# Will this change to a Trainium2 kernel pass its check?

The kernel runs 3 model parts in a row (wan, longf, mobilellm) on the 8 cores of one Trainium2 chip. It is written with Tile and Bass and kept as a source tree under src/, which a build step joins into one file. The check builds it, runs it in the instruction-level simulator with the race detector on, and compares the outputs with a reference. The source before the change passes.

## The change

~~~diff
--- a/src/common/order.py
+++ b/src/common/order.py
@@ -5,10 +5,12 @@
 def chain(*stages):
     for s in stages:
         yield from s
-def first(n, stage):
-    for _ in range(n):
-        next(stage, None)
-        yield
+def play(*steps):
+    for stage, n in steps:
+        if n is None:
+            drain(stage)
+        for _ in range(n or 0):
+            next(stage, None)
 def along(main, *lanes):
     owed = [0.0] * len(lanes)
     for step, _ in enumerate(main):
--- a/src/common/residual.py
+++ b/src/common/residual.py
@@ -1,20 +1,22 @@
 LAG = 3
 def share_and_add(ctx, name, part_buf, recv_buf, chunks, product, finish, ahead, add):
-    net, lines, sent = ctx.net, ctx.net.pair_lines(chunks), []
+    net, lines, sent, late = ctx.net, ctx.net.pair_lines(chunks), [], None
+    def send(c, ps):
+        part, recv = ctx.arena.next(part_buf), ctx.arena.next(recv_buf)
+        finish(c, part, ps)
+        sent.append((recv, net.swap(f"{name}.{c}", recv, part, lines[c])))
+        ahead(c, part)
     def join(c):
         recv, t = sent[c]
         net.land(t, ctx.nc.vector)
         add(c, recv)
         net.retire(f"{name}.{c}", ctx.nc.vector)
-    for c in range(chunks):
-        part, recv = ctx.arena.next(part_buf), ctx.arena.next(recv_buf)
-        finish(c, part, product(c))
-        sent.append((recv, net.swap(f"{name}.{c}", recv, part, lines[c])))
-        ahead(c, part)
-        if c >= LAG:
-            join(c - LAG)
-        yield
-    for c in range(max(0, chunks - LAG), chunks):
-        join(c)
+    for c in range(chunks + 1 + LAG):
+        ps = product(c) if c < chunks else None
+        if late is not None:
+            send(c - 1, late)
+        late = ps
+        if c > LAG:
+            join(c - LAG - 1)
         yield
 
--- a/src/wan/attention.py
+++ b/src/wan/attention.py
@@ -27,7 +27,10 @@
         if j == 0:
             out[g] = ctx.banks.take(AV, (128, 4, 128), F32)
         accumulate(nc, out[g][:, j, :], [(v[:, 128 * i:128 * i + 128], pT[u][:, b, :]) for b, v in enumerate(values)])
+    def keep(u):
+        t, i = divmod(u, HEADS)
         if i in (3, 5):
-            nc.vector.tensor_add(mix[t][:, 4 * g:4 * g + j + 1, :], out[g][:, 0:j + 1, :], wide(vec.col("b_v", 4 * g, j + 1), 128))
-    yield from pipeline(2 * HEADS, (0, scores), (1, weights), (2, turn), (3, sums))
+            g, n = i // 4, i % 4 + 1
+            nc.vector.tensor_add(mix[t][:, 4 * g:4 * g + n, :], out[g][:, 0:n, :], wide(vec.col("b_v", 4 * g, n), 128))
+    yield from pipeline(2 * HEADS, (0, scores), (1, weights), (2, turn), (4, keep), (3, sums))
 
--- a/src/wan/cross.py
+++ b/src/wan/cross.py
@@ -4,26 +4,35 @@
 from src.common.tables import LN_EXP
 from src.common.types import ACT, ALU, AXIS, F32
 from src.common.vectors import wide
-from src.wan.config import KT
-from src.wan.proj import query_scale, row_sums
+from src.wan.config import HEADS, KT
+from src.wan.proj import query_scale
 S, TR, AV, ACC = (4, 5, 6, 7), (3,), (2,), (0, 1)
 def queries(ctx, t, xb, cq, stat, stat_in):
     nc, a, vec = ctx.nc, ctx.arena, ctx.vecs["wan"]
-    sq = a.next("csq")
-    for g, n in ((0, 4), (1, 2)):
-        ps = ctx.banks.take(ACC, (128, n, 128), F32)
+    sq, ps = a.next("csq"), {}
+    def products(g, n):
+        ps[g] = ctx.banks.take(ACC, (128, n, 128), F32)
         for j in range(n):
             i = 4 * g + j
             w = ctx.stream.get(f"w_cq.{i // 3}", shape=(12, 384))
             at = 128 * (i % 3)
-            accumulate(nc, ps[:, j, :], [(w[:, k, at:at + 128], xb[:, k, :]) for k in range(KT)])
-            if j == 1 and g == 0:
-                yield
+            accumulate(nc, ps[g][:, j, :], [(w[:, k, at:at + 128], xb[:, k, :]) for k in range(KT)])
+    def keep(g, n):
         rows = slice(4 * g, 4 * g + n)
-        nc.vector.tensor_add(cq[:, rows, :], ps[:], wide(vec.col("b_cq", 4 * g, n), 128))
+        nc.vector.tensor_add(cq[:, rows, :], ps[g][:], wide(vec.col("b_cq", 4 * g, n), 128))
         nc.scalar.activation(sq[:, rows, :], cq[:, rows, :], ACT.Square)
-        yield
-    ctx.sums[t] = row_sums(ctx, ACC, f"cq{t}", sq, stat, stat_in, [slice(0, 128)])
+    products(0, 4)
+    yield
+    products(1, 2)
+    keep(0, 4)
+    yield
+    keep(1, 2)
+    yield
+    ps = ctx.banks.take(ACC, (128, 1), F32)
+    accumulate(nc, ps[:], [(sq[:, i, :], ctx.consts.ones[:, 0:1]) for i in range(HEADS)])
+    yield
+    nc.vector.tensor_copy(stat[:], ps[:])
+    ctx.sums[t] = ctx.net.swap(f"cq{t}", stat_in, stat)
     yield
 def attend(ctx, t, cq, stat, stat_in, rc, mix):
     nc, a, vec = ctx.nc, ctx.arena, ctx.vecs["wan"]
@@ -32,9 +41,12 @@
         ps[u], st[u] = ctx.banks.take(S, (128, 2, 256), F32), a.next("st")
         for j in range(2):
             nc.tensor.matmul(ps[u][:, j, :], cq[:, 2 * u + j, :], ck[:, 2 * u + j, :], start=True, stop=True)
+    yield
+    for u in range(3):
         nc.vector.tensor_reduce(st[u][:, 0:2], ps[u][:], axis=AXIS.X, op=ALU.max, negate=True)
     yield
     query_scale(ctx, f"cq{t}", ctx.sums[t], stat, stat_in, rc)
+    yield
     def weights(u):
         p[u] = a.next("p")
         nc.vector.tensor_scalar(st[u][:, 2:4], st[u][:, 0:2], rc[:], None, op0=ALU.mult)
@@ -55,8 +67,9 @@
         for j in range(2):
             i = 2 * u + j
             accumulate(nc, out[g][:, i - 4 * g, :], [(cv[:, b, 128 * i:128 * i + 128], pT[u][:, 2 * j + b, :]) for b in range(2)])
+    def keep(u):
         if u:
-            n = 4 if u == 1 else 2
+            g, n = u // 2, 4 if u == 1 else 2
             nc.vector.tensor_add(mix[:, 4 * g:4 * g + n, :], out[g][:, 0:n, :], wide(vec.col("b_cv", 4 * g, n), 128))
-    yield from pipeline(3, (0, weights), (1, turn), (2, sums))
+    yield from pipeline(3, (0, weights), (1, turn), (3, keep), (2, sums))
 
--- a/src/wan/ffn.py
+++ b/src/wan/ffn.py
@@ -13,8 +13,8 @@
     h = a["h2T"]
     ps = ctx.banks.take((3,), (128, 128), F32)
     column_sums(ctx, ps[:], [xb[:, k, :] for k in range(KT)])
+    yield
     nc.scalar.mul(mean[:], ps[:], 1.0 / D)
-    yield
     for c in range(3):
         rows = slice(4 * c, 4 * c + 4)
         nc.vector.tensor_sub(cen[:, rows, :], res[:, rows, :], mean[:].unsqueeze(1).broadcast_to([128, 4, 128]))
@@ -22,6 +22,7 @@
     yield
     ps = ctx.banks.take((3,), (128, 128), F32)
     column_sums(ctx, ps[:], [sq[:, k, :] for k in range(KT)])
+    yield
     rsqrt(ctx, rstd[:], ps[:], D, EPS)
     yield
     for c in range(3):
@@ -29,7 +30,7 @@
         nc.vector.tensor_mul(cen[:, rows, :], cen[:, rows, :], rstd[:].unsqueeze(1).broadcast_to([128, 4, 128]))
         for k in range(4 * c, 4 * c + 4):
             nc.vector.tensor_scalar(h[:, t, k, :], cen[:, k, :], a["mod_plus"][:, 1, k:k + 1], mod(ctx, 3, k), op0=ALU.mult, op1=ALU.add)
-    yield
+        yield
 def up(ctx, tiles, t=None):
     nc, vec, hid, h = ctx.nc, ctx.vecs["wan"], ctx.arena["hid"], ctx.arena["h2T"]
     for m in tiles:
--- a/src/wan/layer.py
+++ b/src/wan/layer.py
@@ -1,4 +1,4 @@
-from src.common.order import along, chain, drain
+from src.common.order import drain, play
 from src.wan import attention, cross, ffn, ln1, mod, proj, reduce, source, start
 from src.wan.config import HEADS, T
 from src.wan.proj import TURN
@@ -8,8 +8,9 @@
     ctx.stream.ahead(3)
     start.source_vectors(ctx)
     start.vectors(ctx)
+    ctx.stream.ahead(4)
     start.memory_rows(ctx)
-    ctx.stream.ahead(6)
+    ctx.stream.ahead(3)
     start.more_vectors(ctx)
     fetch_more()
     ctx.consts.cast()
@@ -27,8 +28,6 @@
     sent = mod.post(ctx)
     start.products(ctx)
     start.source_products(ctx)
-    drain(start.memory(ctx), source.project(ctx))
-    ctx.source_sent = source.send(ctx)
     start.rotary(ctx)
     ln1.residual(ctx, 1, res[1])
     mod.land(ctx, sent)
@@ -67,6 +66,10 @@
     ctx.q_sums = proj.row_sums(ctx, TURN, "q", sq, a["qstat"], a["qstat_in"], [slice(0, 128), slice(128, 256)])
     ctx.arrivals = [*ctx.net.forward(ctx.k_sent), *ctx.net.forward(ctx.v_sent)]
     yield
+def source_positions(ctx):
+    yield from start.memory(ctx)
+    yield from source.project(ctx)
+    ctx.source_sent = source.send(ctx)
 def before_attention(ctx, res):
     proj.query_scale(ctx, "q", ctx.q_sums, ctx.arena["qstat"], ctx.arena["qstat_in"], ctx.arena["rq"])
     ctx.vecs["wan"].turn(TURN)
@@ -80,30 +83,32 @@
     a, net, nc = ctx.arena, ctx.net, ctx.nc
     ctx.k_in, ctx.v_in, ctx.sums = [a.next("k_in") for _ in range(3)], [a.next("v_in") for _ in range(3)], {}
     res = begin(ctx, fetch_more)
-    k = keys(ctx)
-    for _ in range(HEADS + 2):
-        next(k)
-    drain(along(values(ctx), (k, 0, 1)), queries(ctx))
-    drain(before_attention(ctx, res), prepare)
-    ctx.stream.hold(net, ctx.arrivals[-1])
+    k, v, pieces = keys(ctx), values(ctx), before_attention(ctx, res)
+    play((k, HEADS + 2), (v, 2), (k, None), (v, None), (queries(ctx), None), (source_positions(ctx), None), (pieces, None), (prepare, None))
     for t in ctx.arrivals:
         net.land(t, nc.tensor)
     k_tiles = [a["k_own"], *ctx.k_in]
     v_rows = [v[:, t, :] for v in (a["v_own"], *ctx.v_in) for t in range(2)]
     mix, xb, cq, stat, stat_in, rc = ([a.next(n) for _ in range(2)] for n in ("mixT", "xb", "cqT", "cstat", "cstat_in", "rc"))
+    look = attention.attend(ctx, k_tiles, v_rows, mix)
     out = [reduce.attention_out(ctx, t, "w_o", mix[t], res[t], xb[t], 2, "in_o") for t in range(2)]
     query = [cross.queries(ctx, t, xb[t], cq[t], stat[t], stat_in[t]) for t in range(2)]
-    drain(along(attention.attend(ctx, k_tiles, v_rows, mix), (out[0], 9, 1)))
+    play((look, 10), (out[0], 1), (look, 1), (out[0], 1), (look, 1), (out[0], 1), (look, 1), (out[0], 1), (look, 1),
+         (out[0], 1), (look, 1), (out[0], 1), (look, None), (out[0], 1), (query[0], 1))
     for name in ("k_near", "k_far", "k_hop", "v_near", "v_far", "v_hop"):
         net.retire(name, nc.tensor)
     mix2, xb2 = [a.next("mixT") for _ in range(2)], [a.next("xb") for _ in range(2)]
     seek = [cross.attend(ctx, t, cq[t], stat[t], stat_in[t], rc[t], mix2[t]) for t in range(2)]
     out2 = [reduce.attention_out(ctx, t, "w_co", mix2[t], res[t], xb2[t], None, "in_co") for t in range(2)]
-    drain(query[0], along(seek[0], (chain(reduce.add_bias(ctx, res[0], 2), out[1]), 0, 1)))
-    drain(along(out2[0], (chain(query[1], reduce.add_bias(ctx, res[1], 2)), 2, 1)))
-    drain(along(seek[1], (ffn.norm(ctx, 0, res[0], xb2[0]), 0, 1)))
-    drain(along(out2[1], (ffn.up(ctx, range(0, 9), 0), 2, 1.5)))
-    drain(along(ffn.norm(ctx, 1, res[1], xb2[1]), (reduce.add_bias(ctx, res[0], 1), 0, 1)), ffn.up(ctx, range(0, 9), 1),
-          reduce.add_bias(ctx, res[1], 1), ffn.up(ctx, range(9, 18)))
+    norm = [ffn.norm(ctx, t, res[t], xb2[t]) for t in range(2)]
+    play((query[0], 1), (out[1], 1), (query[0], 2), (out[1], 1), (query[0], 1), (out[1], 1), (seek[0], 1), (out[1], 1), (seek[0], 3),
+         (out[1], 1), (seek[0], 1), (out[1], 1), (seek[0], 1), (out[1], 1), (query[1], 1), (seek[0], 1), (query[1], 2), (seek[0], 1),
+         (reduce.add_bias(ctx, res[0], 2), None), (out2[0], 1), (query[1], 1), (out2[0], 1), (query[1], 1), (out2[0], 1), (seek[1], 1), (out2[0], 1),
+         (seek[1], 3), (out2[0], 1), (seek[1], 1), (out2[0], 1), (seek[1], 1), (out2[0], 1), (norm[0], 1), (seek[1], 1), (norm[0], 1),
+         (seek[1], 1), (reduce.add_bias(ctx, res[1], 2), None), (out2[1], 1), (norm[0], 2), (out2[1], 1), (norm[0], 1), (out2[1], 1), (norm[0], 1), (out2[1], 1),
+         (norm[0], 1))
+    up = [ffn.up(ctx, range(18), t) for t in range(2)]
+    play((up[0], 3), (out2[1], 1), (up[0], 1), (out2[1], 1), (up[0], 1), (out2[1], 1), (norm[1], 1), (up[0], 1), (norm[1], 1),
+         (reduce.add_bias(ctx, res[0], 1), None), (up[0], 1), (norm[1], 1), (up[0], 1), (norm[1], None), (up[0], None), (reduce.add_bias(ctx, res[1], 1), None), (up[1], None))
     drain(ffn.down(ctx, res, half_done))
 
--- a/src/wan/plan.py
+++ b/src/wan/plan.py
@@ -10,23 +10,23 @@
         Buf("b_vrows", (16, 128), BF16, s, s), Buf("b_vcols", (128, 16), F32, s, s),
         Buf("e_vrows", (24, 128), BF16, s, "w_mod"), Buf("e_vcols", (128, 24), F32, s, "w_q"),
         Buf("w_vrows", (96, 128), BF16, s, "w_mem"), Buf("w_vcols", (128, 96), F32, s, "w_down"),
-        Buf("s_vrows", (8, 128), BF16, s, "w_mod"), Buf("s_vcols", (128, 8), F32, s, "w_mod"),
-        Buf("bg", (128, 12), F32, s, "w_q"), Buf("gg", (128, 2), F32, s, "w_mod"), Buf("bg_source", (128, 2), F32, s, "w_mod"),
+        Buf("s_vrows", (8, 128), BF16, s, "w_mod"), Buf("s_vcols", (128, 8), F32, s, "w_mem"),
+        Buf("bg", (128, 12), F32, s, "w_q"), Buf("gg", (128, 2), F32, s, "w_mem"), Buf("bg_source", (128, 2), F32, s, "w_mem"),
         Buf("mod_own", (128, 9), F32, s, "w_mod"), Buf("mod_rows", (9, 128), F32, s, "w_mod"),
         Buf("mods_rows", (72, 128), F32, s, "w_mod"), Buf("mods", (128, 72), F32, s, "w_down"),
         Buf("mod_plus", (128, 2, KT), F32, s, "w_up"), Buf("mod_bias", (128, 3, KT), F32, s, "w_down"),
         Buf("x_rows", (128, 2, 1536), BF16, s, "w_mod"), Buf("n_rows", (128, 2, 1536), BF16, s, "w_mod"),
         Buf("bn", (128, 2, 3, 6), F32, s, s), Buf("mv", (128, 2, 2), F32, s, s),
         Buf("nT", (128, 2, KT, 128), BF16, s, "w_mod"),
-        Buf("mem_rows", (128, 2, 1536), BF16, s, "w_mod"), Buf("memT", (128, KT, MEM), BF16, s, "w_mod"),
-        Buf("ck_part", (128, 2, MEM), BF16, s, "w_q"), Buf("cv_part", (128, 2, 192), BF16, s, "w_q"),
-        Buf("ck_sq", (128, 2, MEM), BF16, s, "w_mod"), Buf("ck_sum", (1, MEM), F32, s, "w_q"), Buf("ck_sums", (8, MEM), F32, s, "w_mem"),
+        Buf("mem_rows", (128, 2, 1536), BF16, s, "w_mem"), Buf("memT", (128, KT, MEM), BF16, "w_q", "w_mem"),
+        Buf("ck_part", (128, 2, MEM), BF16, "w_mem", "w_mem"), Buf("cv_part", (128, 2, 192), BF16, "w_mem", "w_mem"),
+        Buf("ck_sq", (128, 2, MEM), BF16, "w_mem", "w_mem"), Buf("ck_sum", (1, MEM), F32, "w_mem", "w_mem"), Buf("ck_sums", (8, MEM), F32, s, "w_mem"),
         Buf("xres", (128, KT, 128), F32, s, "w_down", copies=2),
         Buf("hT", (128, 2, KT, 128), BF16, "w_mod", "w_q"),
         Buf("cs_rows", (128, 2, 2, 64), BF16, s, "w_mod"), Buf("cs_twice", (128, 2, 2, 128), BF16, s, "w_mod"),
         Buf("cosT", (128, T), F32, s, "w_q"), Buf("sinT", (128, T), F32, s, "w_q"),
-        Buf("xg", (128, 2, T), BF16, "w_kv", "w_mem", copies=3), Buf("sq", (128, 6, T), BF16, "w_kv", "w_mem", copies=2),
-        Buf("t1", (128, 2, T), F32, "w_kv", "w_mem", copies=2), Buf("t3", (128, 2, T), F32, "w_kv", "w_mem", copies=3),
+        Buf("xg", (128, 2, T), BF16, "w_kv", "w_q", copies=2), Buf("sq", (128, 6, T), BF16, "w_kv", "w_q"),
+        Buf("t1", (128, 2, T), F32, "w_kv", "w_q", copies=2), Buf("t3", (128, 2, T), F32, "w_kv", "w_kv", copies=3),
         Buf("kstat", (128, T), F32, "w_kv", "w_q"), Buf("kstat_in", (128, T), F32, s, "w_kv"),
         Buf("rk", (128, T), F32, "w_kv", "w_mem", copies=2),
         Buf("qstat", (128, 2), F32, s, "w_down"), Buf("qstat_in", (128, 2), F32, s, "w_down"), Buf("rq", (128, 2), F32, s, "w_down"),
@@ -60,11 +60,11 @@
         out.append(Load(f"{w}.{c}", ((0, 128, (12, n)), None, tall(ins["wan_" + w], slice(384 * c, 384 * c + n)))))
     for c in range(3):
         tall12("w_mod", c)
-    out.append(Load("w_ckv", ((0, 128, (12, 192)), None, tall(ins["wan_w_ck"], slice(0, 192))),
-                    ((12 * 192, 128, (12, 192)), None, tall(ins["wan_w_cv"], slice(0, 192)))))
     for w in ("w_k", "w_v", "w_q"):
         for c in range(2):
             tall12(w, c)
+    out.append(Load("w_ckv", ((0, 128, (12, 192)), None, tall(ins["wan_w_ck"], slice(0, 192))),
+                    ((12 * 192, 128, (12, 192)), None, tall(ins["wan_w_cv"], slice(0, 192)))))
     for w in ("w_o", "w_cq", "w_co"):
         for c in range(2):
             if w == "w_cq":
~~~

## Review

The diff moves the memory projection after the queries, reorders stream loads, shortens several buffer lifetimes and interleaves stages by hand. Beyond the diff, no line of src/ has been printed yet. Which files does src/ hold, so that the arena, stream, bank and network code can be located?

~~~text
$ wc -l src/*
    1 src/NAME
  206 src/build.py
   60 src/common/arena.py
   39 src/common/consts.py
   15 src/common/context.py
   99 src/common/exchange.py
    5 src/common/fetch.py
   16 src/common/layernorm.py
    6 src/common/matmul.py
   19 src/common/norms.py
   29 src/common/order.py
    7 src/common/rank0.py
   19 src/common/residual.py
   27 src/common/softmax.py
   43 src/common/stream.py
    9 src/common/tables.py
    9 src/common/transpose.py
    6 src/common/types.py
   28 src/common/vectors.py
   35 src/longf/attention.py
   10 src/longf/config.py
   21 src/longf/handover.py
   19 src/longf/layer.py
   19 src/longf/output.py
   36 src/longf/plan.py
   30 src/longf/qkv.py
    7 src/longf/specs.py
   24 src/longf/start.py
   49 src/longf/sublayer.py
   11 src/main.py
   35 src/mobilellm/attention.py
   10 src/mobilellm/config.py
   37 src/mobilellm/handover.py
   36 src/mobilellm/layer.py
   44 src/mobilellm/plan.py
   39 src/mobilellm/qkv.py
    6 src/mobilellm/specs.py
   24 src/mobilellm/start.py
   70 src/mobilellm/sublayer.py
   50 src/schedule.py
   32 src/wan/attention.py
   11 src/wan/config.py
   61 src/wan/cross.py
   78 src/wan/ffn.py
  108 src/wan/layer.py
   24 src/wan/ln1.py
   50 src/wan/mod.py
   19 src/wan/output.py
   81 src/wan/plan.py
   67 src/wan/proj.py
   33 src/wan/reduce.py
   52 src/wan/source.py
   12 src/wan/specs.py
   48 src/wan/start.py
 1931 total
~~~

The listing shows the arena in src/common/arena.py and the layer order in src/wan/layer.py. How does the arena place buffers, and what do the stage names in a Buf entry mean for its lifetime?

~~~text
$ cat -n src/common/arena.py | sed -n '1,60p'
1	from dataclasses import dataclass
2	from concourse import bass, mybir
3	BANK = 2048
4	LIMIT = 212_800
5	@dataclass(frozen=True)
6	class Buf:
7	    name: str
8	    shape: tuple
9	    dtype: object
10	    first: str
11	    last: str
12	    copies: int = 1
13	    @property
14	    def slot_bytes(self):
15	        n = 1
16	        for d in self.shape[1:]:
17	            n *= d
18	        return -(-n * mybir.dt.size(self.dtype) // 32) * 32
19	    @property
20	    def bytes(self):
21	        return self.slot_bytes * self.copies
22	def place(bufs, stages):
23	    at = {s: i for i, s in enumerate(stages)}
24	    span = {b.name: (at[b.first], at[b.last]) for b in bufs}
25	    placed = {}
26	    for b in sorted(bufs, key=lambda b: -b.bytes * (1 + span[b.name][1] - span[b.name][0])):
27	        lo, hi = span[b.name]
28	        assert lo <= hi, b.name
29	        taken = sorted((placed[o.name], placed[o.name] + o.bytes) for o in bufs
30	                       if o.name in placed and span[o.name][0] <= hi and lo <= span[o.name][1])
31	        off = 0
32	        for a, z in taken:
33	            if off + b.bytes <= a:
34	                break
35	            off = max(off, z)
36	        assert off + b.bytes <= LIMIT, f"SBUF plan: no room for {b.name}"
37	        placed[b.name] = off
38	    return placed
39	class Arena:
40	    def __init__(self, pool, bufs, stages):
41	        self.pool, self.bufs = pool, {b.name: b for b in bufs}
42	        assert len(self.bufs) == len(bufs), "two buffers of one name"
43	        self.offsets, self.made, self.turn = place(bufs, stages), {}, {}
44	    def __getitem__(self, name):
45	        if name not in self.made:
46	            self.made[name] = self.next(name)
47	        return self.made[name]
48	    def next(self, name):
49	        b = self.bufs[name]
50	        turn = self.turn[name] = self.turn.get(name, -1) + 1
51	        off = self.offsets[name] + b.slot_bytes * (turn % b.copies)
52	        return self.pool.tile(list(b.shape), b.dtype, name=f"{name}_{turn}", offset=off)
53	class Banks:
54	    def __init__(self, pool):
55	        self.pool, self.turn, self.count = pool, {}, 0
56	    def take(self, ring, shape, dtype):
57	        turn = self.turn[ring] = self.turn.get(ring, -1) + 1
58	        self.count += 1
59	        bank = ring[turn % len(ring)]
60	        return self.pool.tile(list(shape), dtype, name=f"ps{self.count}", offset=bank * BANK)
~~~

Lines 22 to 38 place buffers whose stage spans overlap apart, and line 52 gives each tile a fixed offset in one pool, so short spans permit sharing. Which buffers, stages and stream loads does src/wan/plan.py hold before the change?

~~~text
$ cat -n src/wan/plan.py | sed -n '1,80p'
1	from src.common.arena import Buf
2	from src.common.stream import Load, tall
3	from src.common.types import BF16, F32
4	from src.wan.config import FF_OWN, KT, MEM, T, UP_TILES
5	STAGES = ["w_start", "w_mod", "w_kv", "w_q", "w_mem", "w_att", "w_cross", "w_ln2", "w_up", "w_down", "w_out"]
6	def bufs():
7	    s = "w_start"
8	    return [
9	        Buf("cond_rows", (12, 128), BF16, s, s), Buf("condT", (128, 12), BF16, s, s),
10	        Buf("b_vrows", (16, 128), BF16, s, s), Buf("b_vcols", (128, 16), F32, s, s),
11	        Buf("e_vrows", (24, 128), BF16, s, "w_mod"), Buf("e_vcols", (128, 24), F32, s, "w_q"),
12	        Buf("w_vrows", (96, 128), BF16, s, "w_mem"), Buf("w_vcols", (128, 96), F32, s, "w_down"),
13	        Buf("s_vrows", (8, 128), BF16, s, "w_mod"), Buf("s_vcols", (128, 8), F32, s, "w_mod"),
14	        Buf("bg", (128, 12), F32, s, "w_q"), Buf("gg", (128, 2), F32, s, "w_mod"), Buf("bg_source", (128, 2), F32, s, "w_mod"),
15	        Buf("mod_own", (128, 9), F32, s, "w_mod"), Buf("mod_rows", (9, 128), F32, s, "w_mod"),
16	        Buf("mods_rows", (72, 128), F32, s, "w_mod"), Buf("mods", (128, 72), F32, s, "w_down"),
17	        Buf("mod_plus", (128, 2, KT), F32, s, "w_up"), Buf("mod_bias", (128, 3, KT), F32, s, "w_down"),
18	        Buf("x_rows", (128, 2, 1536), BF16, s, "w_mod"), Buf("n_rows", (128, 2, 1536), BF16, s, "w_mod"),
19	        Buf("bn", (128, 2, 3, 6), F32, s, s), Buf("mv", (128, 2, 2), F32, s, s),
20	        Buf("nT", (128, 2, KT, 128), BF16, s, "w_mod"),
21	        Buf("mem_rows", (128, 2, 1536), BF16, s, "w_mod"), Buf("memT", (128, KT, MEM), BF16, s, "w_mod"),
22	        Buf("ck_part", (128, 2, MEM), BF16, s, "w_q"), Buf("cv_part", (128, 2, 192), BF16, s, "w_q"),
23	        Buf("ck_sq", (128, 2, MEM), BF16, s, "w_mod"), Buf("ck_sum", (1, MEM), F32, s, "w_q"), Buf("ck_sums", (8, MEM), F32, s, "w_mem"),
24	        Buf("xres", (128, KT, 128), F32, s, "w_down", copies=2),
25	        Buf("hT", (128, 2, KT, 128), BF16, "w_mod", "w_q"),
26	        Buf("cs_rows", (128, 2, 2, 64), BF16, s, "w_mod"), Buf("cs_twice", (128, 2, 2, 128), BF16, s, "w_mod"),
27	        Buf("cosT", (128, T), F32, s, "w_q"), Buf("sinT", (128, T), F32, s, "w_q"),
28	        Buf("xg", (128, 2, T), BF16, "w_kv", "w_mem", copies=3), Buf("sq", (128, 6, T), BF16, "w_kv", "w_mem", copies=2),
29	        Buf("t1", (128, 2, T), F32, "w_kv", "w_mem", copies=2), Buf("t3", (128, 2, T), F32, "w_kv", "w_mem", copies=3),
30	        Buf("kstat", (128, T), F32, "w_kv", "w_q"), Buf("kstat_in", (128, T), F32, s, "w_kv"),
31	        Buf("rk", (128, T), F32, "w_kv", "w_mem", copies=2),
32	        Buf("qstat", (128, 2), F32, s, "w_down"), Buf("qstat_in", (128, 2), F32, s, "w_down"), Buf("rq", (128, 2), F32, s, "w_down"),
33	        Buf("ck", (128, 6, MEM), BF16, s, "w_ln2"), Buf("cv", (128, 2, 768), BF16, s, "w_ln2"),
34	        Buf("k_own", (128, 6, T), BF16, "w_kv", "w_att"), Buf("k_in", (128, 6, T), BF16, s, "w_att", copies=3),
35	        Buf("v_own", (128, 2, 768), BF16, "w_kv", "w_att"), Buf("v_in", (128, 2, 768), BF16, s, "w_att", copies=3),
36	        Buf("qT", (128, 6, T), BF16, "w_q", "w_att"),
37	        Buf("p", (128, 1024), BF16, "w_att", "w_ln2", copies=3),
38	        Buf("pT", (128, 8, 128), BF16, "w_att", "w_ln2", copies=2),
39	        Buf("st", (128, 8), F32, s, "w_down", copies=6),
40	        Buf("mixT", (128, 6, 128), BF16, "w_att", "w_up", copies=2),
41	        Buf("xa", (128, 4, 128), F32, "w_att", "w_up", copies=3),
42	        Buf("xb", (128, KT, 128), BF16, "w_att", "w_up", copies=2),
43	        Buf("part", (128, 4, 128), BF16, "w_att", "w_down", copies=6),
44	        Buf("in_o", (128, 4, 128), BF16, "w_q", "w_cross", copies=6),
45	        Buf("in_co", (128, 4, 128), BF16, "w_att", "w_up", copies=6),
46	        Buf("in_down", (128, 4, 128), BF16, "w_ln2", "w_down", copies=6),
47	        Buf("cqT", (128, 6, 128), BF16, "w_att", "w_ln2", copies=2), Buf("csq", (128, 6, 128), BF16, "w_att", "w_cross", copies=1),
48	        Buf("cstat", (128, 1), F32, s, "w_down", copies=2), Buf("cstat_in", (128, 1), F32, s, "w_down", copies=2),
49	        Buf("rc", (128, 1), F32, s, "w_down", copies=2),
50	        Buf("mean", (128, 128), F32, "w_ln2", "w_up", copies=2), Buf("rstd", (128, 128), F32, "w_ln2", "w_up", copies=2),
51	        Buf("cen", (128, KT, 128), BF16, "w_ln2", "w_up", copies=2), Buf("sq2", (128, KT, 128), BF16, "w_ln2", "w_up", copies=2),
52	        Buf("h2T", (128, 2, KT, 128), BF16, "w_ln2", "w_up"),
53	        Buf("hid", (128, UP_TILES, T), BF16, "w_up", "w_down"),
54	        Buf("x3T", (128, KT, T), BF16, "w_down", "w_out"), Buf("x3b", (128, 8, 6, 32), BF16, "w_down", "l_qkv"),
55	        Buf("y_rows", (128, 2, 1536), BF16, "w_out", "m_out"),
56	    ]
57	def loads(ins):
58	    out = []
59	    def tall12(w, c, n=384):
60	        out.append(Load(f"{w}.{c}", ((0, 128, (12, n)), None, tall(ins["wan_" + w], slice(384 * c, 384 * c + n)))))
61	    for c in range(3):
62	        tall12("w_mod", c)
63	    out.append(Load("w_ckv", ((0, 128, (12, 192)), None, tall(ins["wan_w_ck"], slice(0, 192))),
64	                    ((12 * 192, 128, (12, 192)), None, tall(ins["wan_w_cv"], slice(0, 192)))))
65	    for w in ("w_k", "w_v", "w_q"):
66	        for c in range(2):
67	            tall12(w, c)
68	    for w in ("w_o", "w_cq", "w_co"):
69	        for c in range(2):
70	            if w == "w_cq":
71	                tall12(w, c)
72	            else:
73	                out.append(Load(f"{w}.{c}", ((0, 128, (6, 768)), None, tall(ins["wan_" + w], slice(768 * c, 768 * c + 768)))))
74	    for c in range(6):
75	        tall12("w_up", c, min(384, FF_OWN - 384 * c))
76	    down = ins["wan_w_down"]
77	    for c in range(6):
78	        cols = slice(256 * c, 256 * c + 256)
79	        out.append(Load(f"w_down.{c}", ((0, 128, (17, 256)), None, tall(down[0:17 * 128, :], cols)),
80	                        ((17 * 256, 64, (256,)), None, down[17 * 128:FF_OWN, cols])))
~~~

Hazards so far: PSUM banks whose kept products now outlive other takes, source buffers now living until w_mem, and in_o, whose span no longer overlaps that of t3, so that the two may share bytes. Which bank rings and which buffers do the product, finish, ahead and add functions of reduce.py use?

~~~text
$ cat -n src/wan/reduce.py | sed -n '1,33p'
1	from src.common.matmul import accumulate
2	from src.common.residual import share_and_add
3	from src.common.types import F32
4	from src.common.vectors import wide
5	from src.wan.mod import mod
6	ACC = (0, 1)
7	def attention_out(ctx, t, weight, mix, res, xb, scale, recv):
8	    nc, xa = ctx.nc, {}
9	    def product(c):
10	        ps = ctx.banks.take(ACC, (128, 4, 128), F32)
11	        for j in range(4):
12	            m = 4 * c + j
13	            w, at = ctx.stream.get(f"{weight}.{m // 6}", shape=(6, 768)), 128 * (m % 6)
14	            accumulate(nc, ps[:, j, :], [(w[:, i, at:at + 128], mix[:, i, :]) for i in range(6)])
15	        return ps
16	    def finish(c, part, ps):
17	        if scale is None:
18	            nc.scalar.copy(part[:], ps[:])
19	        else:
20	            nc.vector.tensor_mul(part[:], ps[:], wide(mod(ctx, scale, 4 * c, 4), 128))
21	    def ahead(c, part):
22	        xa[c] = ctx.arena.next("xa")
23	        nc.gpsimd.tensor_add(xa[c][:], res[:, 4 * c:4 * c + 4, :], part[:])
24	    def add(c, got):
25	        nc.vector.tensor_add(xb[:, 4 * c:4 * c + 4, :], xa[c][:], got[:])
26	        nc.gpsimd.tensor_add(res[:, 4 * c:4 * c + 4, :], xa[c][:], got[:])
27	    yield from share_and_add(ctx, f"{weight}{t}", "part", recv, 3, product, finish, ahead, add)
28	def add_bias(ctx, res, row):
29	    nc, bias = ctx.nc, ctx.arena["mod_bias"]
30	    for c in range(3):
31	        rows = res[:, 4 * c:4 * c + 4, :]
32	        nc.gpsimd.tensor_add(rows, rows, wide(bias[:, row, 4 * c:4 * c + 4], 128))
33	    yield
~~~

The cross change delays several reads of PSUM behind a yield. Which rings, buffers and engines does the unchanged part of src/wan/cross.py use in queries and attend?

~~~text
$ cat -n src/wan/cross.py | sed -n '1,61p'
1	from src.common.matmul import accumulate
2	from src.common.order import pipeline
3	from src.common.softmax import flip
4	from src.common.tables import LN_EXP
5	from src.common.types import ACT, ALU, AXIS, F32
6	from src.common.vectors import wide
7	from src.wan.config import KT
8	from src.wan.proj import query_scale, row_sums
9	S, TR, AV, ACC = (4, 5, 6, 7), (3,), (2,), (0, 1)
10	def queries(ctx, t, xb, cq, stat, stat_in):
11	    nc, a, vec = ctx.nc, ctx.arena, ctx.vecs["wan"]
12	    sq = a.next("csq")
13	    for g, n in ((0, 4), (1, 2)):
14	        ps = ctx.banks.take(ACC, (128, n, 128), F32)
15	        for j in range(n):
16	            i = 4 * g + j
17	            w = ctx.stream.get(f"w_cq.{i // 3}", shape=(12, 384))
18	            at = 128 * (i % 3)
19	            accumulate(nc, ps[:, j, :], [(w[:, k, at:at + 128], xb[:, k, :]) for k in range(KT)])
20	            if j == 1 and g == 0:
21	                yield
22	        rows = slice(4 * g, 4 * g + n)
23	        nc.vector.tensor_add(cq[:, rows, :], ps[:], wide(vec.col("b_cq", 4 * g, n), 128))
24	        nc.scalar.activation(sq[:, rows, :], cq[:, rows, :], ACT.Square)
25	        yield
26	    ctx.sums[t] = row_sums(ctx, ACC, f"cq{t}", sq, stat, stat_in, [slice(0, 128)])
27	    yield
28	def attend(ctx, t, cq, stat, stat_in, rc, mix):
29	    nc, a, vec = ctx.nc, ctx.arena, ctx.vecs["wan"]
30	    ck, cv, ps, p, pT, st, out = a["ck"], a["cv"], {}, {}, {}, {}, {}
31	    for u in range(3):
32	        ps[u], st[u] = ctx.banks.take(S, (128, 2, 256), F32), a.next("st")
33	        for j in range(2):
34	            nc.tensor.matmul(ps[u][:, j, :], cq[:, 2 * u + j, :], ck[:, 2 * u + j, :], start=True, stop=True)
35	        nc.vector.tensor_reduce(st[u][:, 0:2], ps[u][:], axis=AXIS.X, op=ALU.max, negate=True)
36	    yield
37	    query_scale(ctx, f"cq{t}", ctx.sums[t], stat, stat_in, rc)
38	    def weights(u):
39	        p[u] = a.next("p")
40	        nc.vector.tensor_scalar(st[u][:, 2:4], st[u][:, 0:2], rc[:], None, op0=ALU.mult)
41	        ctx.tables.use(LN_EXP)
42	        for j in range(2):
43	            nc.scalar.activation(p[u][:, 256 * j:256 * j + 256], ps[u][:, j, :], ACT.Exp, bias=st[u][:, 2 + j:3 + j], scale=rc[:], accum_out=st[u][:, 4 + j:5 + j])
44	    def turn(u):
45	        nc.vector.reciprocal(st[u][:, 6:8], st[u][:, 4:6])
46	        for j in range(2):
47	            part = p[u][:, 256 * j:256 * j + 256]
48	            nc.vector.tensor_scalar(part, part, st[u][:, 6 + j:7 + j], None, op0=ALU.mult)
49	        pT[u] = a.next("pT")
50	        flip(ctx, TR, p[u][:, 0:512], [(128 * b, 128) for b in range(4)], pT[u][:, 0:4, :], nc.vector.tensor_copy)
51	    def sums(u):
52	        g = u // 2
53	        if u != 1:
54	            out[g] = ctx.banks.take(AV, (128, 4, 128), F32)
55	        for j in range(2):
56	            i = 2 * u + j
57	            accumulate(nc, out[g][:, i - 4 * g, :], [(cv[:, b, 128 * i:128 * i + 128], pT[u][:, 2 * j + b, :]) for b in range(2)])
58	        if u:
59	            n = 4 if u == 1 else 2
60	            nc.vector.tensor_add(mix[:, 4 * g:4 * g + n, :], out[g][:, 0:n, :], wide(vec.col("b_cv", 4 * g, n), 128))
61	    yield from pipeline(3, (0, weights), (1, turn), (2, sums))
~~~

The plays count steps by hand, so the definition of pipeline decides which step holds which stage. In what order does pipeline run its stages, and how do drain and along advance, as printed from order.py?

~~~text
$ grep -rnE '.*' src/common/order.py
1:def drain(*stages):
2:    for s in stages:
3:        for _ in s:
4:            pass
5:def chain(*stages):
6:    for s in stages:
7:        yield from s
8:def first(n, stage):
9:    for _ in range(n):
10:        next(stage, None)
11:        yield
12:def along(main, *lanes):
13:    owed = [0.0] * len(lanes)
14:    for step, _ in enumerate(main):
15:        for n, (stage, first, rate) in enumerate(lanes):
16:            if step >= first:
17:                owed[n] += rate
18:            while owed[n] >= 1.0:
19:                owed[n] -= 1.0
20:                next(stage, None)
21:        yield
22:    for stage, _, _ in lanes:
23:        yield from stage
24:def pipeline(n, *steps):
25:    for i in range(n + max(skew for skew, _ in steps)):
26:        for skew, work in steps:
27:            if 0 <= i - skew < n:
28:                work(i - skew)
29:        yield
~~~

The (0,1) ring is shared by reduce.py line 6 and cross.py line 9. In the third play out[1] takes a bank, query[0] takes one, and out[1] takes again, so its kept product lies on the bank of the newer one. Which page lines describe a pool.tile placed by offset and when its bytes are handed to the next tile?

~~~text
$ grep -rnE 'tile\(.*offset|`offset|offset=N|offset tile|earlier tile|later tile|newer tile|older tile' docs
(library or docs, not printed)
~~~

The search points to docs/trainium-docs/programming-models/02-tile.md lines 48 to 65 for tiles placed by offset, where the first write of such a tile is held back until earlier tiles on the same bytes have been used for the last time. Which accesses does that wait cover?

~~~text
$ cat -n docs/trainium-docs/programming-models/02-tile.md | sed -n '44,76p'
(library or docs, not printed)
~~~

02-tile.md line 48 says that the first write of a tile placed by offset waits for the last use of earlier tiles on the same bytes, and line 62 that the compile stops with a deadlock report where one instruction reads a tile and writes another tile on the same bytes. Does src/schedule.py leave the order of instructions to Tile or fix it?

~~~text
$ cat -n src/schedule.py | sed -n '1,50p'
1	from src.common import consts
2	from src.common.arena import Arena, Banks
3	from src.common.context import Ctx
4	from src.common.exchange import Net
5	from src.common.order import chain, drain
6	from src.common.rank0 import store
7	from src.common.stream import Stream, ring_buf
8	from src.common.tables import Tables
9	from src.common.types import BF16
10	from src.longf import handover as longf_handover
11	from src.longf import layer as longf
12	from src.longf import output as longf_output
13	from src.longf import plan as longf_plan
14	from src.longf import start as longf_start
15	from src.mobilellm import handover as mobilellm_handover
16	from src.mobilellm import layer as mobilellm
17	from src.mobilellm import plan as mobilellm_plan
18	from src.mobilellm import start as mobilellm_start
19	from src.wan import layer as wan
20	from src.wan import output as wan_output
21	from src.wan import plan as wan_plan
22	def run(tc, ins, outs, sbuf, psum):
23	    nc = tc.nc
24	    stages = wan_plan.STAGES + longf_plan.STAGES + mobilellm_plan.STAGES
25	    arena = Arena(sbuf, [ring_buf(stages), *consts.bufs(stages), *wan_plan.bufs(), *longf_plan.bufs(stages[0]), *mobilellm_plan.bufs(stages[0])], stages)
26	    ctx = Ctx(nc, tc, ins, outs, arena, Banks(psum))
27	    ctx.net, ctx.rank, ctx.tables = Net(tc), nc.partition_id(), Tables(nc)
28	    ctx.stream = Stream(tc, arena, wan_plan.loads(ins) + longf_plan.loads(ins) + mobilellm_plan.loads(ins))
29	    holds = [nc.dram_tensor(f"y{i}_hold", shape, BF16) for i, shape in enumerate(([1024, 1536], [640, 768]))]
30	    with tc.manual_schedule():
31	        ctx.consts = consts.Consts(ctx)
32	        handed = []
33	        wan.run(ctx, lambda: (longf_start.fetches(ctx), mobilellm_start.fetches(ctx)),
34	                chain(longf.prepare(ctx), mobilellm.prepare(ctx)), lambda: handed.append(longf_handover.send(ctx)))
35	        drain(wan_output.rows(ctx))
36	        y0 = wan_output.send(ctx, holds[0])
37	        longf.run(ctx, handed[0])
38	        longf_output.rows(ctx)
39	        h = mobilellm_handover.columns(ctx)
40	        mobilellm_handover.rows(ctx)
41	        y1 = longf_output.send(ctx, holds[1])
42	        def stores():
43	            ctx.stream.ahead(99)
44	            for i, t in enumerate((y0, y1)):
45	                ctx.net.land(t, nc.sync)
46	                store(ctx, outs[i][:, :], holds[i][:, :])
47	        mobilellm.run(ctx, h, stores)
48	        mobilellm.store_rows(ctx)
49	    for name in list(ctx.net.open):
50	        ctx.net.retire(name, nc.sync)
~~~

The pages may tell how an order fixed by hand treats a write that must wait for a use traced after it. Which page lines speak of a manual schedule or of the detected deadlock?

~~~text
$ grep -rnE 'manual_schedule|Deadlock detected' docs/trainium-docs/programming-models
(library or docs, not printed)
~~~

02-tile.md line 184 has every engine keep its written order inside a manual_schedule region without engines=, such as schedule.py line 30 opens; line 206 names a deadlock where an instruction needs a pool slot and the only instruction that frees it is written behind it on its own engine. The kept product of out[1] is freed by the vector engine (reduce.py line 20), not by the engine of the products, so it is not that case. out2 reads rows 0 to 5 of mix2. The cross attend has nine steps (three before pipeline plus six for skew 3 and n 3), while the play counts give seek[0] and seek[1] 1+3+1+1+1+1=8, so keep(2) is left out. The exact wording of the report for unwritten bytes stays open; docs 02-tile.md line 64 speaks of a different case, a value that a loop keeps for its next iteration on bytes shared with another tile. Does the check stop at the read of the mix2 rows that keep(2) leaves unwritten?

## Verdict

1. The change splits cross.attend by yields and moves its final write of mix into keep at skew 3. It replaces most drains by play, which makes the counted steps of a stage and drains it where the count is None; each seek has counts.
2. Before, along (order.py 12-23) ran seek to its end before out2, so mix rows 0-5 were written by cross.py 60.
3. Now attend has three yields before pipeline, and order.py 25 gives 3+3=6 iterations: nine steps. The counts for seek[0] and for seek[1] are 1+3+1+1+1+1=8. Step 8 is iteration 4 (keep(1), sums(2)). Iteration 5, keep(2), writes rows 4-5 and does not run.
4. out2 then multiplies mix[:, i, :] for i in range(6) (reduce.py 14). Rows 4-5 of mix2 are unwritten in a tile placed on the slot of the earlier mixT. This weighs most: bad read.
5. Ring (0,1): out[1] takes p0, query[0] takes one, then p1 takes the bank of p0 before its finish. The vector engine frees p0 (reduce.py 20), 02-tile.md 48 states that wait, and the case of 206 lies on one engine alone; no cycle was found.
6. Source buffers now span w_mem, and local reuse is waited for. Whether in_o lies over t3 was not worked out.
7. Open: the wording of the report for unwritten bytes.

Forecast: bad read.

## The check

~~~text
tile_stack_wan_longf_mobilellm.py: 52 modules, 1804 lines
E   concourse.bass_interp.WorkerFailure: Worker process crashed during simulation: 1 (exit code 1), 2 (exit code 1), 3 (exit code 1), 4 (exit code 1), 5 (exit code 1), 6 (exit code 1), 7 (exit code 1), 8 (exit code 1)
E   Worker 1 raised RuntimeError: Attempt to read data for sbuf tensor mixT_2_9517 (id: 175) accessed memory that's potentially conflicting with
E     - mixT_0_8101 (debug: Some(OpDebugInfo(OpDebugInfoData { op_name: None, tensorizer_id: None, filename: Some("tile_stack_wan_longf_mobilellm.py"), lineno: Some(55), bass_funcname: Some("common_arena__Arena.next"), kernel_name: Some("test_tile_stack_wan_longf_mobilellm:timed_kernel"), 
E    [len(self.mem_ids) = 402]
E   caused by RuntimeError: in instruction I-10917: OpDebugInfo(OpDebugInfoData { op_name: None, tensorizer_id: None, filename: Some("tile_stack_wan_longf_mobilellm.py"), lineno: Some(353), bass_funcname: Some("common_matmul__accumulate"), kernel_name: Some("test_tile_stack_wan_longf_mobilellm:timed_kernel"), 
E   (The other workers' errors are in this exception's `raised`, and on stderr.)
1 failed
~~~

## Finding the cause

The check stopped with the forecast bad read: mixT_2_9517 read in common_matmul accumulate over bytes of mixT_0_8101. How do the yields of attend stand in the changed src/wan/cross.py around query_scale and the pipeline?

~~~text
$ cat -n src/wan/cross.py | sed -n '36,75p'
36	    yield
37	def attend(ctx, t, cq, stat, stat_in, rc, mix):
38	    nc, a, vec = ctx.nc, ctx.arena, ctx.vecs["wan"]
39	    ck, cv, ps, p, pT, st, out = a["ck"], a["cv"], {}, {}, {}, {}, {}
40	    for u in range(3):
41	        ps[u], st[u] = ctx.banks.take(S, (128, 2, 256), F32), a.next("st")
42	        for j in range(2):
43	            nc.tensor.matmul(ps[u][:, j, :], cq[:, 2 * u + j, :], ck[:, 2 * u + j, :], start=True, stop=True)
44	    yield
45	    for u in range(3):
46	        nc.vector.tensor_reduce(st[u][:, 0:2], ps[u][:], axis=AXIS.X, op=ALU.max, negate=True)
47	    yield
48	    query_scale(ctx, f"cq{t}", ctx.sums[t], stat, stat_in, rc)
49	    yield
50	    def weights(u):
51	        p[u] = a.next("p")
52	        nc.vector.tensor_scalar(st[u][:, 2:4], st[u][:, 0:2], rc[:], None, op0=ALU.mult)
53	        ctx.tables.use(LN_EXP)
54	        for j in range(2):
55	            nc.scalar.activation(p[u][:, 256 * j:256 * j + 256], ps[u][:, j, :], ACT.Exp, bias=st[u][:, 2 + j:3 + j], scale=rc[:], accum_out=st[u][:, 4 + j:5 + j])
56	    def turn(u):
57	        nc.vector.reciprocal(st[u][:, 6:8], st[u][:, 4:6])
58	        for j in range(2):
59	            part = p[u][:, 256 * j:256 * j + 256]
60	            nc.vector.tensor_scalar(part, part, st[u][:, 6 + j:7 + j], None, op0=ALU.mult)
61	        pT[u] = a.next("pT")
62	        flip(ctx, TR, p[u][:, 0:512], [(128 * b, 128) for b in range(4)], pT[u][:, 0:4, :], nc.vector.tensor_copy)
63	    def sums(u):
64	        g = u // 2
65	        if u != 1:
66	            out[g] = ctx.banks.take(AV, (128, 4, 128), F32)
67	        for j in range(2):
68	            i = 2 * u + j
69	            accumulate(nc, out[g][:, i - 4 * g, :], [(cv[:, b, 128 * i:128 * i + 128], pT[u][:, 2 * j + b, :]) for b in range(2)])
70	    def keep(u):
71	        if u:
72	            g, n = u // 2, 4 if u == 1 else 2
73	            nc.vector.tensor_add(mix[:, 4 * g:4 * g + n, :], out[g][:, 0:n, :], wide(vec.col("b_cv", 4 * g, n), 128))
74	    yield from pipeline(3, (0, weights), (1, turn), (3, keep), (2, sums))
~~~

The lines of cross.py show the yields; the counts of the plays are the other side of the balance. Which lines of the changed src/wan/layer.py play seek, and with which counts do they come before out2?

~~~text
$ grep -rnE 'seek|norm\[|play\(|out2\[' src/wan/layer.py
87:    play((k, HEADS + 2), (v, 2), (k, None), (v, None), (queries(ctx), None), (source_positions(ctx), None), (pieces, None), (prepare, None))
96:    play((look, 10), (out[0], 1), (look, 1), (out[0], 1), (look, 1), (out[0], 1), (look, 1), (out[0], 1), (look, 1),
101:    seek = [cross.attend(ctx, t, cq[t], stat[t], stat_in[t], rc[t], mix2[t]) for t in range(2)]
104:    play((query[0], 1), (out[1], 1), (query[0], 2), (out[1], 1), (query[0], 1), (out[1], 1), (seek[0], 1), (out[1], 1), (seek[0], 3),
105:         (out[1], 1), (seek[0], 1), (out[1], 1), (seek[0], 1), (out[1], 1), (query[1], 1), (seek[0], 1), (query[1], 2), (seek[0], 1),
106:         (reduce.add_bias(ctx, res[0], 2), None), (out2[0], 1), (query[1], 1), (out2[0], 1), (query[1], 1), (out2[0], 1), (seek[1], 1), (out2[0], 1),
107:         (seek[1], 3), (out2[0], 1), (seek[1], 1), (out2[0], 1), (seek[1], 1), (out2[0], 1), (norm[0], 1), (seek[1], 1), (norm[0], 1),
108:         (seek[1], 1), (reduce.add_bias(ctx, res[1], 2), None), (out2[1], 1), (norm[0], 2), (out2[1], 1), (norm[0], 1), (out2[1], 1), (norm[0], 1), (out2[1], 1),
109:         (norm[0], 1))
111:    play((up[0], 3), (out2[1], 1), (up[0], 1), (out2[1], 1), (up[0], 1), (out2[1], 1), (norm[1], 1), (up[0], 1), (norm[1], 1),
112:         (reduce.add_bias(ctx, res[0], 1), None), (up[0], 1), (norm[1], 1), (up[0], 1), (norm[1], None), (up[0], None), (reduce.add_bias(ctx, res[1], 1), None), (up[1], None))
~~~

In the printed lines attend has yields on lines 44, 47 and 49 before a pipeline of six iterations, and lines 104 to 108 of src/wan/layer.py play each seek for eight steps. Does the kernel pass once query_scale and the first iteration share a step, so that eight steps include keep(2)?

The message names a read of mixT_2_9517, the cross mix of tile 0, in accumulate over bytes of mixT_0_8101. In src/wan/cross.py the yields on lines 44, 47 and 49 and the six iterations of line 74 (n 3 plus skew 3) make nine steps. The plays on lines 104 to 108 of src/wan/layer.py give seek[0] and seek[1] 1+3+1+1+1+1=8 steps, and no later play names seek. The ninth step holds keep(2), which writes rows 4 and 5 of mix, so out2 multiplies rows that still hold the mix of attention. The yield after query_scale, added on line 49, is one of the nine steps, and the plays hold no ninth count.

~~~diff
--- a/src/wan/cross.py
+++ b/src/wan/cross.py
@@ -46,7 +46,6 @@
         nc.vector.tensor_reduce(st[u][:, 0:2], ps[u][:], axis=AXIS.X, op=ALU.max, negate=True)
     yield
     query_scale(ctx, f"cq{t}", ctx.sums[t], stat, stat_in, rc)
-    yield
     def weights(u):
         p[u] = a.next("p")
         nc.vector.tensor_scalar(st[u][:, 2:4], st[u][:, 0:2], rc[:], None, op0=ALU.mult)
~~~

The kernel likely passes: seek[0] and seek[1] then have eight steps each, keep(2) runs in the eighth, and rows 4 and 5 of mix2 are written before out2 reads them. The risk left is the remote write of in_o, whose placement was not worked out.

~~~text
tile_stack_wan_longf_mobilellm.py: 52 modules, 1803 lines
Relative error of output 0 in the simulator: 2.441e-03
Relative error of output 1 in the simulator: 4.992e-03
Relative error of output 2 in the simulator: 5.871e-03
1 passed
~~~

## Why

In src/wan/cross.py the changed attend has three yields before its pipeline, whose three units and largest skew of 3 give six iterations: nine steps. The plays in src/wan/layer.py give seek[0] and seek[1] eight steps each, so keep(2), which writes rows 4 and 5 of mix, does not run. The product in reduce.py then reads all six rows. The check stopped in accumulate at a read of mixT_2_9517 over bytes of mixT_0_8101. With the yield after query_scale removed and nothing else changed, attend has eight steps, and the kernel passed. In these versions, the kernel passed where each cross.attend reached its last write of mix before the out2 product that reads it, whether drained or given eight counts for eight steps, and failed where eight counts met nine steps.

Read before the verdict: src/common/arena.py:1-60, src/wan/plan.py:1-80, src/wan/reduce.py:1-33, src/wan/cross.py:1-61, docs/trainium-docs/programming-models/02-tile.md:44-76, src/schedule.py:1-50.
